# Will this change to a Trainium2 kernel pass its check?

The kernel runs 4 model parts in a row (deberta, fastc, griffin, zamba) on the 8 cores of one Trainium2 chip. It is written with Tile and Bass and kept as a source tree under src/, which a build step joins into one file. The check builds it, runs it in the instruction-level simulator with the race detector on, and compares the outputs with a reference. The source before the change passes.

## The change

~~~diff
--- a/src/common/exchange.py
+++ b/src/common/exchange.py
@@ -15,18 +15,18 @@
     def __init__(self, buf, place, src=None):
         self.buf, self.place, self.src = buf, place, src
 class Window:
-    def __init__(self, kit, dsts, root=None):
-        self.kit, self.dsts, self.root = kit, dsts, root
-        outs = [*dsts.values()] + ([root.buf] if root else [])
+    def __init__(self, kit, dsts, roots=()):
+        self.kit, self.dsts, self.roots = kit, dsts, roots
+        outs = [*dsts.values()] + [root.buf for root in roots]
         self.block = kit.tc.collective(replica_groups=GROUPS, shared_outs=outs, sems=len(outs))
         self.cc = self.block.__enter__()
-        self.sems = dict(zip([*dsts, "root"], self.cc.sems))
+        self.sems = dict(zip([*dsts, *range(len(roots))], self.cc.sems))
     def post(self, name, src, **pattern):
         cc, dst, sem = self.cc, self.dsts[name], self.sems[name]
         inc = cc.remote_dma_broadcast_einops(dst, src, remote_sem=sem, **pattern)
         cc.wait_inc(sem, inc, acquire=[dst])
-    def deliver(self, src):
-        cc, root, sem = self.cc, self.root, self.sems["root"]
+    def deliver(self, src, i=0):
+        cc, root, sem = self.cc, self.roots[i], self.sems[i]
         for arm in self.kit.tc.SwitchCoreId([mybir.EngineType.Pool]):
             rank, pa, mask = route_to_root(arm)
             cc.remote_dma(root.place(rank), src, remote_sem=sem, pid=pa.pnc, routing_id=pa.rid, dma_engine_mask=mask)
--- a/src/common/export.py
+++ b/src/common/export.py
@@ -7,6 +7,10 @@
     buf = k.nc.dram_tensor(f"root_out{index}", [a * 128, CORES * f], BF)[:, :]
     parts = buf.rearrange("(a p) f -> p a f", p=128)
     return Part(buf, lambda r: parts[:, :, r * f : (r + 1) * f])
-def store(k, index, part):
-    k.nc.sync.dma_start(out=k.outs[index][:, :], in_=part.buf, cond=k.rank("sync") < 1)
+def tile(k, index, t, f):
+    buf = k.nc.dram_tensor(f"root_out{index}_{t}", [128, CORES * f], BF)[:, :]
+    return Part(buf, lambda r: buf[:, r * f : (r + 1) * f])
+def store(k, index, part, first=0):
+    n = part.buf.shape[0]
+    k.nc.sync.dma_start(out=k.outs[index][first : first + n, :], in_=part.buf, cond=k.rank("sync") < 1)
 
--- a/src/common/kit.py
+++ b/src/common/kit.py
@@ -27,10 +27,10 @@
     def idle(self, count):
         for _ in range(min(count, len(self.jobs))):
             self.jobs.pop(0)()
-    def open(self, root=None, **dsts):
+    def open(self, *roots, **dsts):
         if self.window:
             self.window.close()
-        self.window = Window(self, dsts, root)
+        self.window = Window(self, dsts, roots)
     def __getitem__(self, name):
         return self.t[name]
 
--- a/src/griffin/plan.py
+++ b/src/griffin/plan.py
@@ -17,7 +17,7 @@
         s("g_x1", 2 * ROW, "g.out", "z.out"), s("g_x1g", HROW, "g.out", "g.mlp", copies=2), s("g_hall", KD * HROW, "g.in", "g.end", copies=2),
         s("g_ss8", 2 * HROW, "g.in", "g.end", copies=2), s("g_got", KD * HROW, "g.in", "z.out", copies=2),
         s("g_t", 2 * HROW, "g.mlp", "g.end", copies=2), s("g_gl", 2 * HROW, "g.mlp", "g.end", copies=2), s("g_glr", 2 * HROW, "g.mlp", "g.end", copies=2),
-        s("g_hid", MH * HROW, "g.mlp", "g.end", copies=2), s("g_part", KD * HROW, "g.down", "z.in", copies=2), s("y2T", ROW, "g.end", "z.out"), s("g_rows", ROW, "z.out", "z.end"),
+        s("g_hid", MH * HROW, "g.mlp", "g.end", copies=2), s("g_part", KD * HROW, "g.down", "z.in", copies=2), s("y2T", ROW, "g.end", "z.out"), s("g_rows", ROW, "z.conv", "z.out"),
     ]
     out += [s("g_" + n, 2 * HROW, "g.gate", "g.scan", copies=2) for n in ("thr", "thi", "keep", "q", "iu")] + [s("g_trail", 2 * HROW, "g.gate", "g.scan", copies=4)]
     out += Columns.spans("g_cols", 25, "d.in", "f.ffn1", "g.end")
--- a/src/schedule.py
+++ b/src/schedule.py
@@ -82,31 +82,34 @@
         k.idle(2)
     export.store(k, 1, y1)
     g_mlp.down(k, 0, g_mlp.hidden(k, 0))
-def gate(k):
-    k.idle(8)
-    z_inproj.gate(k)
 def zamba(k):
-    y2, y3 = export.columns(k, 2, 4, 128), export.columns(k, 3, 2, 256)
+    y2, y3 = export.columns(k, 2, 4, 128), [export.tile(k, 3, t, 256) for t in range(2)]
     hid = g_mlp.hidden(k, 1)
     g_mlp.finish(k, 0)
     z_inproj.gather(k)
     g_mlp.down(k, 1, hid)
     z_inproj.norm_factor(k)
     k.idle(len(k.jobs) - 8)
+    z_output.expect(k, y2)
     z_inproj.project(k)
     z_inproj.residual(k)
     z_inproj.convolution(k)
-    z_output.expect(k, y2)
-    z_ssd.run(k, lambda: gate(k))
+    g_mlp.finish(k, 1)
+    k.window.deliver(g_mlp.rows(k)[:])
+    k.idle(8)
+    z_inproj.gate(k)
+    export.store(k, 2, y2)
+    z_ssd.run(k)
+    z_output.residual_rows(k)
     z_output.squares(k)
-    g_mlp.finish(k, 1)
     z_output.project(k)
-    k.window.deliver(g_mlp.rows(k)[:])
-    export.store(k, 2, y2)
-    k.open(y3)
-    k.window.deliver(z_output.finish(k)[:])
+    z_output.norm_factors(k)
+    k.open(*y3)
+    for t in range(2):
+        k.window.deliver(z_output.finish(k, t)[:], t)
     k.window.close()
-    export.store(k, 3, y3)
+    for t in range(2):
+        export.store(k, 3, y3[t], 128 * t)
 def run(tc, ins, outs):
     k = Kit(tc, ins, outs)
     k.add, k.ds = ALU.add, ds
--- a/src/zamba/inproj.py
+++ b/src/zamba/inproj.py
@@ -22,9 +22,9 @@
     nc, rb, banks = k.nc, k["z_rb"], Banks(k, [0, 1, 2, 3])
     u = k.sb("z_u", [128, TILES, TOKENS + PAD + 1])
     nc.vector.memset(u[:, :, :PAD], 0.0)
+    steps(k, product(k, banks, 2 * CH + 2 * STATE, HEADS), rb)
     for i in range(TILES):
         nc.vector.tensor_tensor(out=u[:, i, PAD : PAD + TOKENS], in0=product(k, banks, CH + i * 128, 128)[:], in1=rb[:], op=ALU.mult)
-    steps(k, product(k, banks, 2 * CH + 2 * STATE, HEADS), rb)
 def gate(k):
     nc, gz, banks = k.nc, k.sb("z_gz", [128, HEADS, TOKENS]), Banks(k, [2, 3])
     for i in range(HEADS):
--- a/src/zamba/output.py
+++ b/src/zamba/output.py
@@ -1,37 +1,43 @@
 from src.common import rms
 from src.common.arena import Banks
 from src.common.kit import ALU, BF, F32
-from src.common.matmul import accumulate
 from src.common.reduce import add_up
-from src.zamba.config import EPS, FT, HEADS, INNER, TOKENS
+from src.zamba.config import D, EPS, HEADS, INNER, TOKENS
+TT, OWN, N = TOKENS // 128, D // 8, 512
+def expect(k, root):
+    k.open(root, got=k.sb("z_got", [128, 8, TT * OWN])[:], ss=k.sb("zo_ss8", [8, TOKENS], F32)[:])
+def residual_rows(k):
+    ps, x = k.ps(6, [128, TT, OWN], BF), k.sb("z_xrows", [128, TT, OWN])
+    for t in range(TT):
+        for j in range(2):
+            k.nc.tensor.transpose(ps[:, t, j * 128 : (j + 1) * 128], k["z_x"][:, j, t * 128 : (t + 1) * 128], k["ident"][:])
+    k.nc.vector.tensor_copy(out=x[:], in_=ps[:])
 def squares(k):
     k.window.post("ss", rms.own_squares(k, "zo", 6, [m[:] for m in k["z_mgs"]])[:], repeat="R p t -> S (R p) t")
 def project(k):
     nc, mo = k.nc, k["z_mo"]
-    banks, part = Banks(k, [0, 1, 2, 3]), k.sb("z_part", [128, FT, TOKENS])
-    for f in range(FT):
-        w = k.stream.get(f"z_wo{f // 8}")
-        ps = banks.take([128, TOKENS], F32)
-        accumulate(nc, ps[:], [(w[:, h, (f % 8) * 128 : (f % 8 + 1) * 128], mo[:, h, :]) for h in range(HEADS)])
-        if f % 2:
-            nc.scalar.copy(out=part[:, f, :], in_=ps[:])
-        else:
-            nc.vector.tensor_copy(out=part[:, f, :], in_=ps[:])
-    k.window.post("got", part[:].rearrange("p f t -> p (f t)"), rearrange="R p (S n) -> S p R n")
-def finish(k):
-    nc, rb = k.nc, rms.spread(k, "zo", 7, k["zo_ss8"], INNER, EPS)
-    red = k.ps(0, [128, 2 * TOKENS], F32)
-    add_up(k, red[:], k["z_got"])
-    t, y3T = k.sb("z_yt", [128, 2, TOKENS], F32), k.sb("y3T", [128, 2, TOKENS])
-    for j in range(2):
-        nc.vector.tensor_tensor(out=t[:, j, :], in0=red[:, j * TOKENS : (j + 1) * TOKENS], in1=rb[:], op=ALU.mult)
-        nc.vector.tensor_tensor(out=y3T[:, j, :], in0=t[:, j, :], in1=k["z_x"][:, j, :], op=ALU.add)
-    ps, out = k.ps(4, [128, 2, 256], BF), k.sb("z_rows", [128, 2, 256])
-    for a in range(2):
-        for j in range(2):
-            nc.tensor.transpose(ps[:, a, j * 128 : (j + 1) * 128], y3T[:, j, a * 128 : (a + 1) * 128], k["ident"][:])
-    nc.vector.tensor_copy(out=out[:], in_=ps[:])
+    banks, part = Banks(k, [0, 1, 2, 3]), k.sb("z_part", [128, 8, TT, OWN])
+    for c in range(D // N):
+        w = k.stream.get(f"z_wo{c // 2}")
+        for t in range(TT):
+            ps = banks.take([128, N], F32)
+            for h in range(HEADS):
+                nc.tensor.matmul(ps[:], lhsT=mo[:, h, t * 128 : (t + 1) * 128], rhs=w[:, h, c % 2 * N : (c % 2 + 1) * N], start=h == 0, stop=h == HEADS - 1)
+            out, src = part[:, 2 * c : 2 * c + 2, t, :], ps[:].rearrange("p (s f) -> p s f", s=2)
+            if t:
+                nc.scalar.copy(out=out, in_=src)
+            else:
+                nc.vector.tensor_copy(out=out, in_=src)
+    k.window.post("got", part[:].rearrange("p s t f -> p (s t f)"), rearrange="R p (S n) -> S p R n")
+def norm_factors(k):
+    ps, r = k.ps(7, [128, TT], F32), k.sb("z_rstd", [128, TT], F32)
+    for t in range(TT):
+        k.nc.tensor.matmul(ps[:, t : t + 1], lhsT=k["zo_ss8"][:, t * 128 : (t + 1) * 128], rhs=k["ones8"][:, 0:1], start=True, stop=True)
+    k.nc.vector.tensor_scalar(out=r[:], in0=ps[:], scalar1=1.0 / INNER, scalar2=EPS, op0=ALU.mult, op1=ALU.add)
+    k.nc.gpsimd.tensor_tensor(out=r[:], in0=r[:], in1=k["neghalf"][:].broadcast_to([128, TT]), op=ALU.pow)
+def finish(k, t):
+    ps, out = k.ps(t, [128, OWN], F32), k.sb("y3", [128, OWN])
+    add_up(k, ps[:], k["z_got"][:, :, t * OWN : (t + 1) * OWN])
+    k.nc.vector.scalar_tensor_tensor(out=out[:], in0=ps[:], scalar=k["z_rstd"][:, t : t + 1], in1=k["z_xrows"][:, t, :], op0=ALU.mult, op1=ALU.add)
     return out
-def expect(k, root):
-    k.open(root, got=k.sb("z_got", [128, 8, 2 * TOKENS])[:], ss=k.sb("zo_ss8", [8, TOKENS], F32)[:])
 
--- a/src/zamba/plan.py
+++ b/src/zamba/plan.py
@@ -8,14 +8,14 @@
 def spans():
     s = Span
     out = [
-        s("z_h", KB * ROW, "g.in", "z.ssd"), s("z_ss8", 2 * ROW, "g.in", "z.proj"), s("z_x", 2 * ROW, "z.proj", "z.end"), s("z_wf", KB * COLS * 2, "g.in", "z.ssd"), s("z_gains", 2 * KB * 256, "f.ffn1", "z.ssd"),
+        s("z_h", KB * ROW, "g.in", "z.ssd"), s("z_ss8", 2 * ROW, "g.in", "z.proj"), s("z_x", 2 * ROW, "z.proj", "z.conv"), s("z_wf", KB * COLS * 2, "g.in", "z.ssd"), s("z_gains", 2 * KB * 256, "f.ffn1", "z.ssd"),
         s("z_diag", TAPS * TILES * 256, "f.ffn1", "z.conv"), s("z_mask", 384 * 2, "d.end", "z.ssd"), s("z_sel", HEADS * 512, "d.end", "z.ssd"), s("z_one", 4 * TOKENS, "d.end", "z.ssd"),
         s("z_negA", 4, "f.ffn1", "z.ssd"), s("z_skip", 4 * HEADS, "f.ffn1", "z.ssd"), s("z_skip16", 2 * HEADS, "d.in", "f.ffn1"),
-        s("z_gz", HEADS * ROW, "z.ssd"), s("z_t", 2 * ROW, "z.ssd", copies=3), s("z_u", TILES * (TOKENS + PAD + 1) * 2, "z.proj", "z.conv"),
+        s("z_gz", HEADS * ROW, "z.conv", "z.ssd"), s("z_t", 2 * ROW, "z.conv", copies=3), s("z_u", TILES * (TOKENS + PAD + 1) * 2, "z.proj", "z.conv"),
         s("z_uc", TILES * ROW, "z.conv", "z.ssd"), s("z_dt", 2 * ROW, "z.proj", "z.ssd", copies=3), s("z_run", 64, "z.ssd"),
         s("z_G", 384 * 2, "z.ssd"), s("z_fade", 384 * 2, "z.ssd", copies=4), s("z_link", 384 * 2, "z.ssd", copies=2),
         s("z_vd", 2 * HEADS * 256, "z.ssd"), s("z_mg", 2 * ROW, "z.ssd", copies=8), s("z_mo", HEADS * ROW, "z.ssd", "z.out"),
-        s("z_part", FT * ROW, "z.out"), s("z_got", 16 * ROW, "z.conv", "z.end"), s("zo_ss8", 2 * ROW, "z.conv", "z.end"), s("z_yt", 4 * ROW, "z.end"), s("y3T", 2 * ROW, "z.end"), s("z_rows", 2 * ROW, "z.end"),
+        s("z_part", FT * ROW, "z.out"), s("z_xrows", 2 * ROW, "z.conv", "z.end"), s("z_rstd", 8, "z.out", "z.end"), s("y3", ROW, "z.end", copies=2), s("z_got", 16 * ROW, "z.proj", "z.end"), s("zo_ss8", 2 * ROW, "z.proj", "z.end"),
     ]
     out += Columns.spans("z_cols", 16 + TAPS * TILES + HEADS + 2, "d.in", "f.ffn1", "z.end")
     return out + rms.spans("z", TOKENS, "g.end", "z.ssd") + rms.spans("zo", TOKENS, "z.ssd", "z.end")
--- a/src/zamba/ssd.py
+++ b/src/zamba/ssd.py
@@ -32,17 +32,16 @@
             nc.scalar.activation(out=fade[:, lo : lo + n], in_=ps[:, lo : lo + n], func=AF.Exp, bias=cols[:, b, h : h + 1], scale=1.0)
         out.append(fade)
     return out
-def run(k, gate):
+def run(k):
     nc, uc = k.nc, k["z_uc"]
     cols = token_columns(k)
     put, get = uc[:, HEADS, :], uc[:, HEADS + 1, :]
-    gate()
     ps, G = k.ps(7, [128, 384], F32), k.sb("z_G", [128, 384])
     for b, lo, n in BLOCKS:
         nc.tensor.matmul(ps[:, lo : lo + n], lhsT=put[:, b * 128 : (b + 1) * 128], rhs=get[:, TOKENS - n :], start=True, stop=True)
     nc.vector.tensor_copy(out=G[:], in_=ps[:])
+    vd = scaled_values(k, cols)
     fade = fades(k, cols)
-    vd = scaled_values(k, cols)
     mixes = Banks(k, [2, 3])
     k.t["z_mgs"], mo = [], k.sb("z_mo", [128, HEADS, TOKENS])
     for h in range(HEADS):
~~~

## Review

The diff moves spans in src/griffin/plan.py and src/zamba/plan.py and reorders zamba() in src/schedule.py, so the phase names such as z.conv and z.out decide who may share memory. From the schedule hunk: which statements precede zamba(), and in what order?

~~~text
$ cat -n src/schedule.py | sed -n '1,80p'
1	from contextlib import ExitStack
2	from src.common import consts, export, mlp, warm
3	from src.common.arena import Arena
4	from src.common.kit import AF, ALU, Kit, ds
5	from src.common.stream import Stream
6	from src.deberta import attention as d_attention
7	from src.deberta import inputs as d_inputs
8	from src.deberta import mlp as d_mlp
9	from src.deberta import output as d_output
10	from src.deberta import plan as d_plan
11	from src.deberta import qkv as d_qkv
12	from src.deberta.config import STAGES as D_STAGES
13	from src.fastc import attention as f_attention
14	from src.fastc import conv as f_conv
15	from src.fastc import ffn as f_ffn
16	from src.fastc import inputs as f_inputs
17	from src.fastc import output as f_output
18	from src.fastc import plan as f_plan
19	from src.fastc import qkv as f_qkv
20	from src.fastc import tail as f_tail
21	from src.fastc.config import STAGES as F_STAGES
22	from src.griffin import channels as g_channels
23	from src.griffin import inproj as g_inproj
24	from src.griffin import inputs as g_inputs
25	from src.griffin import mlp as g_mlp
26	from src.griffin import output as g_output
27	from src.griffin import plan as g_plan
28	from src.griffin import recurrent as g_recurrent
29	from src.griffin.config import STAGES as G_STAGES
30	from src.zamba import inproj as z_inproj
31	from src.zamba import inputs as z_inputs
32	from src.zamba import output as z_output
33	from src.zamba import plan as z_plan
34	from src.zamba import ssd as z_ssd
35	from src.zamba.config import STAGES as Z_STAGES
36	STAGES = D_STAGES + F_STAGES + G_STAGES + Z_STAGES
37	def load_inputs(k):
38	    d_inputs.load(k)
39	    f_inputs.load(k)
40	    g_inputs.load(k)
41	    z_inputs.load(k)
42	def deberta(k):
43	    d_inputs.turn_x(k)
44	    d_qkv.first(k)
45	    d_attention.run(k)
46	    f_inputs.patterns(k)
47	    d_output.run(k)
48	    d_mlp.run(k, lambda: f_inputs.build(k))
49	    z_inputs.patterns(k)
50	def build_later_layers(k):
51	    g_inputs.build(k)
52	    z_inputs.build(k)
53	def fastc(k):
54	    y0 = export.rows(k, 0, 96, 768)
55	    f_qkv.expect(k, y0)
56	    f_ffn.first(k, lambda: build_later_layers(k))
57	    f_qkv.run(k)
58	    f_attention.run(k)
59	    export.store(k, 0, y0)
60	    f_output.run(k)
61	    f_conv.run(k)
62	    g_inputs.fold_weights(k)
63	    f_ffn.second(k, lambda: k.idle(4))
64	    g_inproj.expect(k)
65	    f_tail.run(k)
66	def griffin(k):
67	    y1 = export.rows(k, 1, 96, 512)
68	    z_inputs.fold_weights(k)
69	    g_inproj.gather(k)
70	    g_channels.expect(k, y1, **z_inproj.destinations(k))
71	    g_inproj.prepare(k)
72	    k.idle(6)
73	    parts = [g_inproj.project(k, half) for half in range(2)]
74	    k.window.deliver(k["y1"][:])
75	    k.table(AF.Exp)
76	    k.idle(4)
77	    sums = [g_recurrent.gates(k, half, banks) for half, banks in enumerate(((0, 1, 2), (3, 4, 7)))]
78	    for half in range(2):
79	        g_recurrent.scan(k, half, sums[half], *parts[half])
80	    for half in range(2):
~~~

The lines show load, layers and imports, with Arena from src/common/arena.py and STAGES joined from four configs; the griffin part runs y1, gates and scan before zamba(). The text of zamba() stands in the diff. Where do STAGES, ps and the tile accessor sb get defined and used?

~~~text
$ grep -rnE 'STAGES|class |def (sb|ps|take|place|idle|open|close|get|table|rank|finish|down|rows|hidden|expect)\b|k\.ps\(|Banks\(' src
src/griffin/config.py:10:STAGES = ["g.in", "g.proj", "g.gate", "g.scan", "g.out", "g.mlp", "g.down", "g.end"]
src/griffin/output.py:8:    ps = k.ps(6, [128, HALF], F32)
src/griffin/inproj.py:8:def expect(k):
src/griffin/inproj.py:18:    banks = Banks(k, [4, 5])
src/griffin/inproj.py:30:    banks, first = Banks(k, [0, 1, 2, 3]), half * HALF
src/griffin/inproj.py:42:    conv = Banks(k, [4, 5])
src/griffin/mlp.py:7:def hidden(k, half):
src/griffin/mlp.py:9:    banks = Banks(k, [0, 1, 2, 3])
src/griffin/mlp.py:25:def down(k, half, hid):
src/griffin/mlp.py:27:    banks, part = Banks(k, [4, 5, 6, 7]), k.sb("g_part", [128, KD, HALF])
src/griffin/mlp.py:36:def finish(k, half):
src/griffin/mlp.py:39:    ps = k.ps(3, [128, HALF], F32)
src/griffin/mlp.py:42:def rows(k):
src/griffin/mlp.py:43:    ps, out = k.ps(6, [128, 4, 128], BF), k.sb("g_rows", [128, 4, 128])
src/griffin/recurrent.py:9:        ps = k.ps(bank, [128, HALF], F32)
src/griffin/channels.py:3:def expect(k, root, **more):
src/deberta/config.py:9:STAGES = ["d.in", "d.qkv", "d.attn", "d.out", "d.mlp", "d.end"]
src/deberta/output.py:12:    ps = k.ps(0, [128, 1024], F32)
src/deberta/output.py:25:    norms.turn(k, Banks(k, [4, 5]), n[:], KD, norms.affine_evac(k, hT, lambda i: cols.at("ga", i), lambda i: cols.at("ba", i)))
src/deberta/inputs.py:37:    banks = Banks(k, [4, 5, 6, 7])
src/deberta/mlp.py:9:    ps = k.ps(0, [128, 1024], F32)
src/deberta/mlp.py:13:    feed_forward(k, block, ps[:OWN], hT, hid, Banks(k, [2, 3, 6]), Banks(k, [4, 5]), between)
src/deberta/attention.py:8:    mx, out = Banks(k, [7]), k.sb("d_mix", [128, 2, 2, Q])
src/deberta/attention.py:29:    softmax.run(k, units, Banks(k, [0, 2], 2), Banks(k, [4, 5]), jobs, 2)
src/deberta/qkv.py:24:    banks = Banks(k, [4, 5, 6])
src/deberta/qkv.py:34:        return lambda: f(k, *args, k.ps(bank, [128, Q], F32))
src/schedule.py:12:from src.deberta.config import STAGES as D_STAGES
src/schedule.py:21:from src.fastc.config import STAGES as F_STAGES
src/schedule.py:29:from src.griffin.config import STAGES as G_STAGES
src/schedule.py:35:from src.zamba.config import STAGES as Z_STAGES
src/schedule.py:36:STAGES = D_STAGES + F_STAGES + G_STAGES + Z_STAGES
src/schedule.py:114:        spans = consts.spans(STAGES[0], STAGES[-1]) + warm.spans(STAGES[0], STAGES[-1]) + mlp.spans("d.mlp", "f.ffn2") + d_plan.spans() + f_plan.spans() + g_plan.spans() + z_plan.spans()
src/schedule.py:116:        k.arena = Arena(tc, stack, spans + [load.span() for load in loads], STAGES)
src/common/warm.py:9:    on(k, k.ps(bank, [128, N], F32)[:], count)
src/common/kit.py:6:class Kit:
src/common/kit.py:13:    def rank(self, engine):
src/common/kit.py:17:    def sb(self, name, shape, dtype=BF):
src/common/kit.py:21:    def ps(self, bank, shape, dtype=F32):
src/common/kit.py:23:    def table(self, func):
src/common/kit.py:27:    def idle(self, count):
(98 lines in all)
~~~

The result placed sb and ps in src/common/kit.py lines 17 and 21, STAGES in the configs and Arena's construction at src/schedule.py line 116. From the import of src/common/arena.py: how does the arena give offsets to spans, and on what condition may two share bytes?

~~~text
$ cat -n src/common/arena.py | sed -n '1,75p'
1	import random
2	from concourse import bass
3	SBUF_BYTES = 192 * 1024
4	BANK_BYTES = 2048
5	BANKS = 8
6	ALIGN = 32
7	TRIES = 400
8	class Span:
9	    def __init__(self, name, nbytes, first, last=None, copies=1):
10	        self.name, self.first, self.last, self.copies = name, first, last or first, copies
11	        self.nbytes = -(-nbytes // ALIGN) * ALIGN
12	def lay_out(spans, stages):
13	    at = {s: i for i, s in enumerate(stages)}
14	    named = {}
15	    for s in spans:
16	        one = named.setdefault(s.name, (s.nbytes, s.copies, []))
17	        assert one[:2] == (s.nbytes, s.copies) and at[s.first] <= at[s.last], s.name
18	        one[2].append((at[s.first], at[s.last]))
19	    def size(item):
20	        return item[1][0] * item[1][1]
21	    def life(item):
22	        return sum(b - a + 1 for a, b in item[1][2])
23	    seed = random.Random(1)
24	    for _ in range(TRIES):
25	        by_size, by_life, noise = seed.uniform(0.5, 2.5), seed.uniform(0, 3), seed.uniform(0, 1)
26	        order = sorted(named.items(), key=lambda x: -(size(x) ** by_size) * life(x) ** by_life * seed.uniform(1 - noise / 2, 1 + noise))
27	        plan, peak = place(order)
28	        if peak <= SBUF_BYTES:
29	            return plan
30	    raise AssertionError("no plan fits")
31	def place(items):
32	    placed, plan = [], {}
33	    for name, (nbytes, copies, lives) in items:
34	        size = nbytes * copies
35	        busy = sorted((o, o + n) for o, n, other in placed if any(x <= b and a <= y for a, b in lives for x, y in other))
36	        off = 0
37	        for lo, hi in busy:
38	            if off + size <= lo:
39	                break
40	            off = max(off, hi)
41	        placed.append((off, size, lives))
42	        plan[name] = (off, nbytes, copies)
43	    return plan, max(o + n for o, n, _ in placed)
44	class Arena:
45	    def __init__(self, tc, stack, spans, stages):
46	        self.plan = lay_out(spans, stages)
47	        self.turn = {}
48	        self.sbuf = stack.enter_context(tc.tile_pool(name="arena", bufs=1))
49	        self.psum = stack.enter_context(tc.tile_pool(name="banks", bufs=1, space=bass.MemoryType.PSUM))
50	    def sb(self, name, shape, dtype):
51	        off, nbytes, copies = self.plan[name]
52	        i = self.turn.get(name, 0)
53	        self.turn[name] = i + 1
54	        return self.sbuf.tile(shape, dtype, name=f"{name}_{i}", tag=f"{name}_{i}", offset=off + nbytes * (i % copies))
55	    def ps(self, bank, shape, dtype):
56	        i = self.turn["bank"] = self.turn.get("bank", 0) + 1
57	        return self.psum.tile(shape, dtype, name=f"ps{i}", tag=f"ps{i}", offset=bank * BANK_BYTES)
58	class Banks:
59	    def __init__(self, kit, banks, width=1):
60	        self.kit, self.banks, self.width, self.i = kit, banks, width, 0
61	    def take(self, shape, dtype):
62	        bank = self.banks[self.i % len(self.banks)]
63	        self.i += 1
64	        return self.kit.ps(bank, shape, dtype)
~~~

src/common/arena.py lines 35 to 42 place a span clear only of spans whose stages meet, and line 54 makes a tile at that fixed offset. The diff ends z_x at z.conv, yet residual_rows reads it after z_ssd.run. From the ssd hunk: which tiles does run take in between, and which of them could lie on z_x?

~~~text
$ cat -n src/zamba/ssd.py | sed -n '1,75p'
1	from src.common.arena import Banks
2	from src.common.kit import AF, ALU, BF, F32
3	from src.zamba.config import HEADS, HD, TOKENS
4	BLOCKS = ((0, 0, 256), (1, 256, 128))
5	def token_columns(k):
6	    dt, run = k["z_dts"]
7	    ps, cols = k.ps(6, [128, 2, 2 * HEADS], F32), k.sb("z_run", [128, 2, 2 * HEADS], F32)
8	    for b in range(2):
9	        for i, t in enumerate((run, dt)):
10	            k.nc.tensor.transpose(ps[:, b, i * HEADS : (i + 1) * HEADS], t[:, b * 128 : (b + 1) * 128], k["ident32"][:HEADS, :HEADS])
11	    k.nc.vector.tensor_scalar(out=cols[:, :, :HEADS], in0=ps[:, :, :HEADS], scalar1=-1.0, scalar2=None, op0=ALU.mult)
12	    k.nc.vector.tensor_copy(out=cols[:, :, HEADS:], in_=ps[:, :, HEADS:])
13	    return cols
14	def scaled_values(k, cols):
15	    banks, vd = Banks(k, [4, 5]), k.sb("z_vd", [128, 2, HEADS, HD])
16	    for b in range(2):
17	        ps = banks.take([128, HEADS, HD], BF)
18	        for h in range(HEADS):
19	            k.nc.tensor.transpose(ps[:, h, :], k["z_uc"][:, h, b * 128 : (b + 1) * 128], k["ident"][:])
20	        for h in range(HEADS):
21	            k.nc.vector.tensor_scalar(out=vd[:, b, h, :], in0=ps[:, h, :], scalar1=cols[:, b, HEADS + h : HEADS + h + 1], scalar2=None, op0=ALU.mult)
22	    return vd
23	def fades(k, cols):
24	    nc, banks, out = k.nc, Banks(k, [0, 1]), []
25	    run = k["z_dts"][1]
26	    for h in range(HEADS):
27	        ps, fade = banks.take([128, 384], F32), k.sb("z_fade", [128, 384])
28	        for b, lo, n in BLOCKS:
29	            nc.tensor.matmul(ps[:, lo : lo + n], lhsT=k["z_sel"][:, h, :], rhs=run[:, TOKENS - n :], start=b == 0, stop=False, skip_group_check=True)
30	        nc.tensor.matmul(ps[:], lhsT=k["ident"][:], rhs=k["z_mask"][:], start=False, stop=True, skip_group_check=True)
31	        for b, lo, n in BLOCKS:
32	            nc.scalar.activation(out=fade[:, lo : lo + n], in_=ps[:, lo : lo + n], func=AF.Exp, bias=cols[:, b, h : h + 1], scale=1.0)
33	        out.append(fade)
34	    return out
35	def run(k, gate):
36	    nc, uc = k.nc, k["z_uc"]
37	    cols = token_columns(k)
38	    put, get = uc[:, HEADS, :], uc[:, HEADS + 1, :]
39	    gate()
40	    ps, G = k.ps(7, [128, 384], F32), k.sb("z_G", [128, 384])
41	    for b, lo, n in BLOCKS:
42	        nc.tensor.matmul(ps[:, lo : lo + n], lhsT=put[:, b * 128 : (b + 1) * 128], rhs=get[:, TOKENS - n :], start=True, stop=True)
43	    nc.vector.tensor_copy(out=G[:], in_=ps[:])
44	    fade = fades(k, cols)
45	    vd = scaled_values(k, cols)
46	    mixes = Banks(k, [2, 3])
47	    k.t["z_mgs"], mo = [], k.sb("z_mo", [128, HEADS, TOKENS])
48	    for h in range(HEADS):
49	        link = k.sb("z_link", [128, 384])
50	        nc.vector.tensor_tensor(out=link[:], in0=fade[h][:], in1=G[:], op=ALU.mult)
51	        ps = mixes.take([128, TOKENS], F32)
52	        for b, lo, n in BLOCKS:
53	            nc.tensor.matmul(ps[:, TOKENS - n :], lhsT=vd[:, b, h, :], rhs=link[:, lo : lo + n], start=b == 0, stop=b == 1)
54	        t, mg = k.sb("z_mg", [128, TOKENS], F32), k.sb("z_mg", [128, TOKENS], F32)
55	        nc.vector.scalar_tensor_tensor(out=t[:], in0=uc[:, h, :], scalar=k["z_skip"][:, h : h + 1], in1=ps[:], op0=ALU.mult, op1=ALU.add)
56	        nc.vector.tensor_tensor(out=mg[:], in0=t[:], in1=k["z_gz"][:, h, :], op=ALU.mult)
57	        nc.scalar.activation(out=mo[:, h, :], in_=mg[:], func=AF.Copy, scale=k["z_cols_"].at("g_o", h))
58	        k["z_mgs"].append(mg)
~~~

The same hazard has a second side: the diff reads k["z_x"] in residual_rows, and its inproj hunk starts at line 22. Which lines of src/zamba/inproj.py write z_x, and what do gate, convolution and steps take, and in which banks?

~~~text
$ cat -n src/zamba/inproj.py | sed -n '1,65p'
1	from src.common import rms
2	from src.common.arena import Banks
3	from src.common.kit import AF, ALU, F32, ds
4	from src.common.matmul import accumulate
5	from src.common.taps import convolve
6	from src.zamba.config import BLOCK, CH, EPS, HEADS, KB, PAD, STATE, TILES, TOKENS
7	def destinations(k):
8	    return {"z_h": k.sb("z_h", [128, KB, TOKENS])[:], "z_ss": k.sb("z_ss8", [8, TOKENS], F32)[:]}
9	def gather(k):
10	    own = k["y2T"][:, :TOKENS]
11	    k.window.post("z_h", own, repeat="R p t -> S p R t")
12	    k.window.post("z_ss", rms.own_squares(k, "z", 7, [own])[:], repeat="R p t -> S (R p) t")
13	def norm_factor(k):
14	    return rms.spread(k, "z", 6, k["z_ss8"], BLOCK, EPS)
15	def residual(k):
16	    k.nc.vector.tensor_copy(out=k.sb("z_x", [128, 2, TOKENS])[:], in_=k["z_h"][:, ds((k.rank("vector") % 4) * 2, 2), :])
17	def product(k, bank, at, n):
18	    ps = bank.take([128, TOKENS], F32)
19	    accumulate(k.nc, ps[:n], [(k["z_wf"][:, f, at : at + n], k["z_h"][:, f, :]) for f in range(KB)])
20	    return ps
21	def project(k):
22	    nc, rb, banks = k.nc, k["z_rb"], Banks(k, [0, 1, 2, 3])
23	    u = k.sb("z_u", [128, TILES, TOKENS + PAD + 1])
24	    nc.vector.memset(u[:, :, :PAD], 0.0)
25	    for i in range(TILES):
26	        nc.vector.tensor_tensor(out=u[:, i, PAD : PAD + TOKENS], in0=product(k, banks, CH + i * 128, 128)[:], in1=rb[:], op=ALU.mult)
27	    steps(k, product(k, banks, 2 * CH + 2 * STATE, HEADS), rb)
28	def gate(k):
29	    nc, gz, banks = k.nc, k.sb("z_gz", [128, HEADS, TOKENS]), Banks(k, [2, 3])
30	    for i in range(HEADS):
31	        t = k.sb("z_t", [128, TOKENS], F32)
32	        nc.vector.tensor_tensor(out=t[:], in0=product(k, banks, i * 128, 128)[:], in1=k["z_rb"][:], op=ALU.mult)
33	        nc.scalar.activation(out=gz[:, i, :], in_=t[:], func=AF.Silu)
34	def steps(k, ps, rb):
35	    nc, cols = k.nc, k["z_cols_"]
36	    dt, da, run = (k.sb("z_dt", [HEADS, TOKENS], F32) for _ in range(3))
37	    nc.vector.tensor_tensor(out=da[:], in0=ps[:HEADS], in1=rb[:HEADS], op=ALU.mult)
38	    nc.scalar.activation(out=dt[:], in_=da[:], func=AF.Softplus, bias=cols.at("dt_bias"), scale=1.0)
39	    nc.vector.tensor_scalar(out=da[:], in0=dt[:], scalar1=k["z_negA"][:], scalar2=None, op0=ALU.mult)
40	    nc.vector.tensor_tensor_scan(out=run[:], data0=k["z_one"][:], data1=da[:], initial=0.0, op0=ALU.mult, op1=ALU.add)
41	    k.t["z_dts"] = (dt, run)
42	def convolution(k):
43	    nc, u, uc = k.nc, k["z_u"], k.sb("z_uc", [128, TILES, TOKENS])
44	    banks = Banks(k, [4, 5])
45	    for i in range(TILES):
46	        ps = banks.take([128, TOKENS], F32)
47	        convolve(k, ps[:], k["z_diag"][:, i], u[:, i], TOKENS)
48	        nc.scalar.activation(out=uc[:, i, :], in_=ps[:], func=AF.Silu)
~~~

The lines show that inproj.py line 16 takes z_x and that ssd.py lines 47 to 58 take z_mo, z_link and z_mg afterwards, before residual_rows reads z_x; whether their bytes meet is not shown yet. From line 54 of arena.py, tile(offset=): what does Tile do when a new tile covers an older one that is read later?

~~~text
$ grep -rnE 'overlap|released|dealloc|evict|tile_release|reuse[sd]?|slot' docs
(library or docs, not printed)
~~~

The answer is not shown; docs/SKILL.md line 167 lists, among other cases, pool.tile with an offset for a Tile kernel short of SBUF or PSUM in which some tiles are never live at the same time. Which lines of lib/concourse or its stubs state the rule for tile(offset=), a tile's release, and a read after it?

~~~text
$ grep -rnE 'offset=N|`offset`|overlapping tile|tile.*overlap.*(release|wait|tile)|(release|wait).*overlap|after (it|its).*releas|use.after|deadlock.*tile|tile.*deadlock|same bytes' lib/concourse
(library or docs, not printed)
~~~

The rule is not shown; the result pointed to lib/concourse/tile_rust.pyi line 686, which is about priorities, and to lib/concourse/tile_scheduler.py lines 119 and 149, where functions for a deadlock of the tile scheduler are defined. Which lines of tile_rust.pyi describe a pool tile placed at a fixed offset, when it is released, and what happens to a later read?

~~~text
$ grep -rnE 'offset|releas|overlap|stale|last use' lib/concourse/tile_rust.pyi
(library or docs, not printed)
~~~

The result pointed to lib/concourse/tile_rust.pyi lines 128 and 174 for the tile call with an offset and for release, and to line 729 for generated releases. In the stub around line 128: what is promised about tiles that cover each other, and about reading an older tile after a newer one?

~~~text
$ cat -n lib/concourse/tile_rust.pyi | sed -n '108,182p'
(library or docs, not printed)
~~~

The stub lines show the offset argument but no rule, so whether a cover deadlocks, misreads or merely reorders stays open. Following docs/SKILL.md line 167, which sends both offset tiles and the order chosen by the Tile scheduler to another page: which lines say in what order instructions and tiles at an offset are taken?

~~~text
$ grep -rnE 'tile\([^)]*offset|offset=.*(tile|pool)|program order.*(tile|schedul)|schedul.*program order|manual_schedule|tile_set_cur_wait|(tile|scheduler).*deadlock' docs
(library or docs, not printed)
~~~

The result shows the rule in docs/trainium-docs/programming-models/02-tile.md at line 48: offset tiles may overlap, and the first write of a tile waits for tiles that were written before it on the bytes it covers. The line is cut there, before it says until when. How does it and its bullets from line 61 treat an older tile that is still read later?

~~~text
$ cat -n docs/trainium-docs/programming-models/02-tile.md | sed -n '44,72p'
(library or docs, not printed)
~~~

Lines 48 and 62 to 63 answer: overlap is allowed, the first write of a tile waits for the last use of any tile written before it on shared bytes, and two cases are named that stop the compile as a detected deadlock: a single instruction whose input tile and output tile are different tiles on shared bytes, and a tile whose write stands before a loop, an If or a tc.block() that uses it, when that body also writes another tile on the same bytes. Hence z_x depends on issue order, since residual_rows is written after z_ssd.run. Does src fix engine order by manual_schedule, where else is z_x named, and what are the zamba sizes and stages?

~~~text
$ grep -rnE 'manual_schedule|issue_after|high_priority|z_x\b|^(TOKENS|HEADS|FT|KB|ROW|TILES).*=|^STAGES = \["z' src
src/griffin/config.py:1:TOKENS, D, BLOCK, WIDTH, FF = 512, 1024, 512, 1280, 3072
src/griffin/config.py:5:KB, KR, KD = BLOCK // 128, WIDTH // 128, D // 128
src/griffin/plan.py:6:ROW = TOKENS * 2
src/deberta/config.py:1:TOKENS, D, FF, HEADS, HD = 768, 768, 3072, 12, 64
src/deberta/plan.py:7:ROWS = {"bo": "b_o", "ba": "b_a", "bdown": "b_down"}
src/schedule.py:118:        stack.enter_context(tc.manual_schedule())
src/common/mlp.py:6:TILES = CHUNK // 128
src/common/vectors.py:3:ROWS = 96
src/fastc/config.py:1:TOKENS, D, FF, HEADS, HD = 768, 512, 2048, 8, 64
src/fastc/plan.py:7:ROWS = {"bf1": "b_f1down", "bo": "b_o", "bpw2": "b_pw2", "bf2": "b_f2down"}
src/zamba/config.py:1:TOKENS, D, BLOCK, INNER, STATE = 256, 2048, 1024, 4096, 128
src/zamba/config.py:2:HEADS, HD = 4, 128
src/zamba/config.py:4:KB = BLOCK // 128
src/zamba/config.py:5:TILES = HEADS + 2
src/zamba/config.py:7:FT = D // 128
src/zamba/config.py:10:STAGES = ["z.in", "z.proj", "z.conv", "z.ssd", "z.out", "z.end"]
src/zamba/output.py:28:        nc.vector.tensor_tensor(out=y3T[:, j, :], in0=t[:, j, :], in1=k["z_x"][:, j, :], op=ALU.add)
src/zamba/inproj.py:16:    k.nc.vector.tensor_copy(out=k.sb("z_x", [128, 2, TOKENS])[:], in_=k["z_h"][:, ds((k.rank("vector") % 4) * 2, 2), :])
src/zamba/plan.py:7:ROW = TOKENS * 2
src/zamba/plan.py:11:        s("z_h", KB * ROW, "g.in", "z.ssd"), s("z_ss8", 2 * ROW, "g.in", "z.proj"), s("z_x", 2 * ROW, "z.proj", "z.end"), s("z_wf", KB * COLS * 2, "g.in", "z.ssd"), s("z_gains", 2 * KB * 256, "f.ffn1", "z.ssd"),
~~~

The answer is yes: src/schedule.py line 118 enters manual_schedule without an engine list; z_x is written at src/zamba/inproj.py line 16, and the grep shows its old reader only at src/zamba/output.py line 28. HEADS is 4. Whether the packed bytes of z_x meet a z.ssd tile was not computed. Does the check report a deadlock?

## Verdict

1. The change ends z_x at z.conv, but residual_rows reads it on PE after z_ssd.run. The old span ran to z.end and covered the old reader, output.py line 28.
2. arena.py lines 35 to 42 keep apart only spans whose stages meet, so z_x may now share bytes with tiles the diff marks as starting at z.ssd, among them z_vd, z_fade, z_link, z_G, z_run, z_mg, z_mo.
3. By 02-tile.md line 48, the first write of a covering tile waits for the last use of whatever tiles were written before it on shared bytes; schedule.py line 118 fixes the written order on each engine.
4. In ssd.py, vector writes t and mg (lines 54 to 56) before the next head's link (line 50), and the PE matmul at line 53 reads link. If z_mg of heads 0 to 2 covers z_x, vector waits for the residual_rows transposes, while PE stands at an earlier matmul waiting for vector: a cycle. z_vd, z_link, z_fade or z_G closes it likewise.
5. z_mo alone would not: scalar writes it at line 57, and no later matmul in the loop reads it. The last head's t and mg are also harmless.
6. Open: arena.py tries random orders drawn from a fixed seed, and the resulting plan was not computed, so the overlap is likely, not shown. Also open: rms.spread and add_up, the earlier z_got window with its remote writes, the two root semaphores, and the moved g_rows and z_gz spans.
7. The z_x cycle weighs most; the likely result is a deadlock.

Forecast: deadlock.

## The check

~~~text
tile_stack_deberta_fastc_griffin_zamba.py: 50 modules, 1722 lines
E   concourse.bass_interp.DeadlockException: Deadlock detected!
E   Tile z_mg_1_4892 (needed by I-4894, InstTensorTensor from src/zamba/ssd.py:55) is waiting for a slot of tag 'z_mg_1' (without tag= or offset=, a tile's tag is its name) of pool 'arena' (bufs=1); live tiles on the bytes of that tag's free slots: z_x_0_4110.
E   If tiles on the same bytes must be live at the same time, give one of them other bytes, for example with offset= or a larger ring window.
Core 0 deadlocked waiting for tile slot z_mg_1_4892 (space=SB, bytes=131072, tag=Some("z_mg_1_arena_97")) in I-4894
(cores stuck: [0]; every core's waits and its program are in check.log)
1 failed
~~~

## Finding the cause

The check names z_x_0_4110 as live on the bytes of z_mg_1_4892, needed at src/zamba/ssd.py line 55, which fits the cycle through vector and PE. The remedy lies in the order of zamba() or in the span. Where does src/schedule.py now call residual_rows, and what stands between residual and z_ssd.run?

~~~text
$ cat -n src/schedule.py | sed -n '80,128p'
80	    for half in range(2):
81	        g_output.project(k, half)
82	        k.idle(2)
83	    export.store(k, 1, y1)
84	    g_mlp.down(k, 0, g_mlp.hidden(k, 0))
85	def zamba(k):
86	    y2, y3 = export.columns(k, 2, 4, 128), [export.tile(k, 3, t, 256) for t in range(2)]
87	    hid = g_mlp.hidden(k, 1)
88	    g_mlp.finish(k, 0)
89	    z_inproj.gather(k)
90	    g_mlp.down(k, 1, hid)
91	    z_inproj.norm_factor(k)
92	    k.idle(len(k.jobs) - 8)
93	    z_output.expect(k, y2)
94	    z_inproj.project(k)
95	    z_inproj.residual(k)
96	    z_inproj.convolution(k)
97	    g_mlp.finish(k, 1)
98	    k.window.deliver(g_mlp.rows(k)[:])
99	    k.idle(8)
100	    z_inproj.gate(k)
101	    export.store(k, 2, y2)
102	    z_ssd.run(k)
103	    z_output.residual_rows(k)
104	    z_output.squares(k)
105	    z_output.project(k)
106	    z_output.norm_factors(k)
107	    k.open(*y3)
108	    for t in range(2):
109	        k.window.deliver(z_output.finish(k, t)[:], t)
110	    k.window.close()
111	    for t in range(2):
112	        export.store(k, 3, y3[t], 128 * t)
113	def run(tc, ins, outs):
114	    k = Kit(tc, ins, outs)
115	    k.add, k.ds = ALU.add, ds
116	    with ExitStack() as stack:
117	        spans = consts.spans(STAGES[0], STAGES[-1]) + warm.spans(STAGES[0], STAGES[-1]) + mlp.spans("d.mlp", "f.ffn2") + d_plan.spans() + f_plan.spans() + g_plan.spans() + z_plan.spans()
118	        loads = d_plan.loads(k.ins) + f_plan.loads(k.ins) + g_plan.loads(k.ins) + z_plan.loads(k)
119	        k.arena = Arena(tc, stack, spans + [load.span() for load in loads], STAGES)
120	        k.stream = Stream(k, loads)
121	        stack.enter_context(tc.manual_schedule())
122	        consts.build(k)
123	        warm.build(k)
124	        load_inputs(k)
125	        deberta(k)
126	        fastc(k)
127	        griffin(k)
128	        zamba(k)
~~~

The deadlock message concerns z_x, whose span ends at z.conv while z_xrows begins at z.conv. A cure by an earlier residual_rows would take bank 6 sooner, the bank that norm_factor hands to rms.spread. Does src/common/rms.py keep z_rb in PSUM or SBUF, and which tiles does it take?

~~~text
$ cat -n src/common/rms.py | sed -n '1,45p'
1	from src.common.arena import Span
2	from src.common.kit import AF, BF, F32
3	def spans(prefix, n, first, last):
4	    return [Span(f"{prefix}_sq", 2 * n, first, last, copies=2), Span(f"{prefix}_ss", 4 * n, first, last), 
5	            Span(f"{prefix}_rms", 4 * n, first, last), Span(f"{prefix}_rb", 4 * n, first, last)]
6	def own_squares(k, prefix, bank, tiles):
7	    n = tiles[0].shape[1]
8	    ps = k.ps(bank, [128, n], F32)
9	    for i, t in enumerate(tiles):
10	        sq = k.sb(f"{prefix}_sq", [128, n], BF)
11	        k.nc.scalar.activation(out=sq[:], in_=t, func=AF.Square)
12	        k.nc.tensor.matmul(ps[:1], lhsT=k["ones"][:, 0:1], rhs=sq[:], start=i == 0, stop=i == len(tiles) - 1)
13	    row = k.sb(f"{prefix}_ss", [1, n], F32)
14	    k.nc.vector.tensor_copy(out=row[:], in_=ps[:1])
15	    return row
16	def spread(k, prefix, bank, every, count, eps):
17	    n = every.shape[1]
18	    ps = k.ps(bank, [128, n], F32)
19	    k.nc.tensor.matmul(ps[:], lhsT=k["ones8"][:], rhs=every[:], start=True, stop=True)
20	    log, rb = k.sb(f"{prefix}_rms", [128, n], F32), k.sb(f"{prefix}_rb", [128, n], F32)
21	    k.nc.scalar.activation(out=log[:], in_=ps[:], func=AF.Ln, bias=k[f"eps{eps}"][:], scale=1.0 / count)
22	    k.nc.scalar.activation(out=rb[:], in_=log[:], func=AF.Exp, scale=-0.5)
23	    return rb
~~~

The message names z_x_0_4110 as the live tile, and no other, but an earlier place for residual_rows meets g_mlp.finish and rows, which the diff also moved before the gate. Which banks, tiles and sources do finish, rows and down use in src/griffin/mlp.py?

~~~text
$ cat -n src/griffin/mlp.py | sed -n '1,50p'
1	from src.common import rms
2	from src.common.arena import Banks
3	from src.common.kit import AF, ALU, BF, F32
4	from src.common.matmul import accumulate
5	from src.common.reduce import add_up
6	from src.griffin.config import D, EPS, HALF, HID, KD, MH, TOKENS
7	def hidden(k, half):
8	    nc, w, hall, ss8 = k.nc, k.stream.get("g_gu"), k[f"g_hall{half}"], k[f"g_ss{half}"]
9	    banks = Banks(k, [0, 1, 2, 3])
10	    hid = k.sb("g_hid", [128, MH, HALF])
11	    def product(at):
12	        ps = banks.take([128, HALF], F32)
13	        accumulate(nc, ps[:], [(w[:, f, at : at + 128], hall[:, f, :]) for f in range(KD)])
14	        return ps
15	    rb = None
16	    for m in range(MH):
17	        gate, up = product(m * 128), product(HID + m * 128)
18	        rb = rb or rms.spread(k, "g", 7, ss8, D, EPS)
19	        t, gl, glr = (k.sb(name, [128, HALF], F32) for name in ("g_t", "g_gl", "g_glr"))
20	        nc.vector.tensor_tensor(out=t[:], in0=gate[:], in1=rb[:], op=ALU.mult)
21	        nc.scalar.activation(out=gl[:], in_=t[:], func=AF.Gelu_apprx_tanh)
22	        nc.gpsimd.tensor_tensor(out=glr[:], in0=gl[:], in1=rb[:], op=ALU.mult)
23	        nc.vector.tensor_tensor(out=hid[:, m, :], in0=up[:], in1=glr[:], op=ALU.mult)
24	    return hid
25	def down(k, half, hid):
26	    nc, w = k.nc, k.stream.get("g_down")
27	    banks, part = Banks(k, [4, 5, 6, 7]), k.sb("g_part", [128, KD, HALF])
28	    for f in range(KD):
29	        ps = banks.take([128, HALF], F32)
30	        accumulate(nc, ps[:], [(w[:, m, f * 128 : (f + 1) * 128], hid[:, m, :]) for m in range(MH)])
31	        if f % 2:
32	            nc.scalar.copy(out=part[:, f, :], in_=ps[:])
33	        else:
34	            nc.vector.tensor_copy(out=part[:, f, :], in_=ps[:])
35	    k.window.post(f"got{half}", part[:], rearrange="R p S t -> S p R t")
36	def finish(k, half):
37	    here = slice(half * HALF, (half + 1) * HALF)
38	    y2T = k["y2T"] if half else k.sb("y2T", [128, TOKENS])
39	    ps = k.ps(3, [128, HALF], F32)
40	    add_up(k, ps[:], k[f"g_got{half}"])
41	    k.nc.vector.tensor_tensor(out=y2T[:, here], in0=ps[:], in1=k["g_x1"][:, here], op=ALU.add)
42	def rows(k):
43	    ps, out = k.ps(6, [128, 4, 128], BF), k.sb("g_rows", [128, 4, 128])
44	    for a in range(4):
45	        k.nc.tensor.transpose(ps[:, a, :], k["y2T"][:, a * 128 : (a + 1) * 128], k["ident"][:])
46	    k.nc.vector.tensor_copy(out=out[:], in_=ps[:])
47	    return out
~~~

The check stopped at z_mg_1_4892 because of the z_x bytes; the spans decide which tiles may lie there. What do the changed lines of src/zamba/plan.py now give for z_x, z_xrows and the other zamba tiles?

~~~text
$ cat -n src/zamba/plan.py | sed -n '1,24p'
1	from src.common import rms
2	from src.common.arena import Span
3	from src.common.columns import Columns, row, rows_of
4	from src.common.kit import ds
5	from src.common.stream import Load
6	from src.zamba.config import CH, COLS, FT, HEADS, INNER, KB, PAD, STATE, TAPS, TILES, TOKENS
7	ROW = TOKENS * 2
8	def spans():
9	    s = Span
10	    out = [
11	        s("z_h", KB * ROW, "g.in", "z.ssd"), s("z_ss8", 2 * ROW, "g.in", "z.proj"), s("z_x", 2 * ROW, "z.proj", "z.conv"), s("z_wf", KB * COLS * 2, "g.in", "z.ssd"), s("z_gains", 2 * KB * 256, "f.ffn1", "z.ssd"),
12	        s("z_diag", TAPS * TILES * 256, "f.ffn1", "z.conv"), s("z_mask", 384 * 2, "d.end", "z.ssd"), s("z_sel", HEADS * 512, "d.end", "z.ssd"), s("z_one", 4 * TOKENS, "d.end", "z.ssd"),
13	        s("z_negA", 4, "f.ffn1", "z.ssd"), s("z_skip", 4 * HEADS, "f.ffn1", "z.ssd"), s("z_skip16", 2 * HEADS, "d.in", "f.ffn1"),
14	        s("z_gz", HEADS * ROW, "z.conv", "z.ssd"), s("z_t", 2 * ROW, "z.conv", copies=3), s("z_u", TILES * (TOKENS + PAD + 1) * 2, "z.proj", "z.conv"),
15	        s("z_uc", TILES * ROW, "z.conv", "z.ssd"), s("z_dt", 2 * ROW, "z.proj", "z.ssd", copies=3), s("z_run", 64, "z.ssd"),
16	        s("z_G", 384 * 2, "z.ssd"), s("z_fade", 384 * 2, "z.ssd", copies=4), s("z_link", 384 * 2, "z.ssd", copies=2),
17	        s("z_vd", 2 * HEADS * 256, "z.ssd"), s("z_mg", 2 * ROW, "z.ssd", copies=8), s("z_mo", HEADS * ROW, "z.ssd", "z.out"),
18	        s("z_part", FT * ROW, "z.out"), s("z_xrows", 2 * ROW, "z.conv", "z.end"), s("z_rstd", 8, "z.out", "z.end"), s("y3", ROW, "z.end", copies=2), s("z_got", 16 * ROW, "z.proj", "z.end"), s("zo_ss8", 2 * ROW, "z.proj", "z.end"),
19	    ]
20	    out += Columns.spans("z_cols", 16 + TAPS * TILES + HEADS + 2, "d.in", "f.ffn1", "z.end")
21	    return out + rms.spans("z", TOKENS, "g.end", "z.ssd") + rms.spans("zo", TOKENS, "z.ssd", "z.end")
22	def columns(k):
23	    def v(name):
24	        return k.ins["zamba_" + name]
~~~

The lines show src/schedule.py line 103 calling residual_rows after z_ssd.run, while src/zamba/plan.py line 11 ends z_x at z.conv and line 18 begins z_xrows there. rms.py line 20 keeps z_rb by k.sb, so bank 6 need not hold it. Does the check pass once residual_rows stands between the gate and z_ssd.run?

The message names z_mg_1_4892, written at src/zamba/ssd.py line 55 (line 56 of the listing before the change), waiting for z_x_0_4110 on its bytes. The changed src/zamba/plan.py line 11 ends z_x at z.conv, so arena.py may place z_mg (z.ssd) there. The last reader of z_x, the transposes of residual_rows, is written at src/schedule.py line 103, after z_ssd.run. manual_schedule keeps that order on PE: the transposes stand behind the matmuls of ssd.py for the later heads (line 53 of the listing before the change). Those need link, which vector writes (line 50 of that listing) only after the z_mg writes of the earlier head. Vector waits for the transposes, PE waits for vector. The late residual_rows call together with the shortened z_x span set it off; z_xrows already begins at z.conv.

~~~diff
--- a/src/schedule.py
+++ b/src/schedule.py
@@ -98,9 +98,9 @@
     k.window.deliver(g_mlp.rows(k)[:])
     k.idle(8)
     z_inproj.gate(k)
+    z_output.residual_rows(k)
     export.store(k, 2, y2)
     z_ssd.run(k)
-    z_output.residual_rows(k)
     z_output.squares(k)
     z_output.project(k)
     z_output.norm_factors(k)
~~~

The build likely schedules without a cycle, because the transposes of z_x now stand on PE before the first z.ssd tile is taken, and the layout of the arena is unchanged. The run then likely passes; the second window and the norm factors remain the less certain parts.

~~~text
tile_stack_deberta_fastc_griffin_zamba.py: 50 modules, 1722 lines
Relative error of output 0 in the simulator: 3.490e-03
Relative error of output 1 in the simulator: 4.742e-03
Relative error of output 2 in the simulator: 7.241e-03
Relative error of output 3 in the simulator: 8.332e-03
1 passed
~~~

The fix was run again with one part left out at a time (lines of the changed kernel):
- src/schedule.py:101: needed; without it: E   KeyError: 'z_xrows'
- src/schedule.py:103: needed; without it: E   concourse.bass_interp.DeadlockException: Deadlock detected!

## Why

The diff ended z_x at z.conv in src/zamba/plan.py, while src/schedule.py called residual_rows, whose PE transposes read z_x, after z_ssd.run. The build deadlocked: z_mg_1_4892 waited for bytes on which z_x_0_4110 was live. In the written order, the vector write of that tile precedes the next head's link, and the matmul reading link precedes those transposes on PE; the message names the two tiles, not this ring. With the call moved before z_ssd.run and the span still short, the check passed; with the late call kept too, a deadlock came back, its tiles not printed. Restoring the longer span alone was not run. In these runs the span ending at z.conv failed with z_x read after z_ssd.run and held with its only read before; the source before the change held with z.end and a later read.

Read before the verdict: src/schedule.py:1-80, src/common/arena.py:1-75, src/zamba/ssd.py:1-75, src/zamba/inproj.py:1-65, lib/concourse/tile_rust.pyi:108-182, docs/trainium-docs/programming-models/02-tile.md:44-72.
